# Will this change to a Trainium2 kernel pass its check?

The kernel runs 3 model parts in a row (ditl, mixerb, mamba370) on the 8 cores of one Trainium2 chip. It is written with Tile and Bass and kept as a source tree under src/, which a build step joins into one file. The check builds it, runs it in the instruction-level simulator with the race detector on, and compares the outputs with a reference. The source before the change passes.

## The change

~~~diff
--- a/src/ditl/loads.py
+++ b/src/ditl/loads.py
@@ -7,8 +7,8 @@
     for load in (
         (sb("d.condb"), [(sb("d.condb")[:], ins["ditl_cond"][:, :].rearrange("o (p f) -> (o p) f", f=1))]),
         tile(0),
+        tile(1),
         (sb("d.wmod01"), [(sb("d.wmod01")[:], wmod[:, 0:4])]),
-        tile(1),
         tile(2),
         tile(3),
     ):
@@ -18,10 +18,8 @@
         (rows[0:1, :], ctx.row("ditl_b_q")),
         (rows[1:2, :], ctx.row("ditl_b_k")),
         (rows[2:10, :], ctx.rows("ditl_b_up")),
-    ]), (sb("d.bmodb"), [
-        (sb("d.bmodb")[:, 0:2], ins["ditl_b_mod"][0:2048].rearrange("(v p k) -> p v k", v=2, k=8)),
-        (sb("d.bmodb")[:, 2:4], ins["ditl_b_mod"][3072:5120].rearrange("(v k p) -> p v k", v=2, p=128)),
-    ])])
+        (rows[10:26, :], ins["ditl_b_mod"][3072:5120].rearrange("(o p) -> o p", p=128)),
+    ]), (sb("d.bmodb"), [(sb("d.bmodb")[:], ins["ditl_b_mod"][0:2048].rearrange("(v p k) -> p v k", v=2, k=8))])])
     burst([(sb("d.w" + n), [(sb("d.w" + n)[:], ins["ditl_w_" + n][:, :].rearrange("(p k) f -> p k f", k=8))]) for n in ("q", "k", "v")])
     bmod = ins["ditl_b_mod"][:].rearrange("(o v p) -> o v p", o=1, p=1024)
     burst([
--- a/src/ditl/mod.py
+++ b/src/ditl/mod.py
@@ -15,10 +15,11 @@
     return ctx.exchange.gather(
         ctx.sb("d.modg")[0:8, 2048 * c : 2048 * c + 2048], ctx.sb("d.modrow")[0:128:32, c, :], "R g f -> S R (g f)")
 def bias(ctx):
-    nc, raw, cols = ctx.nc, ctx.sb("d.bmodb"), ctx.sb("d.bmodc")
-    for v in range(2):
-        nc.vector.tensor_copy(cols[:, 2 * v], raw[:, 2 * v])
-        nc.vector.tensor_single_scalar(cols[:, 2 * v + 1], raw[:, 2 * v + 1], 1.0, OP.add)
+    nc, cols, vec = ctx.nc, ctx.sb("d.bmodc"), ctx.sb("d.vec.cols")
+    nc.vector.tensor_copy(cols[:, 0], ctx.sb("d.bmodb")[:, 0])
+    nc.vector.tensor_single_scalar(cols[:, 1], ctx.sb("d.bmodb")[:, 1], 1.0, OP.add)
+    nc.gpsimd.tensor_copy(cols[:, 2], vec[:, 10:18])
+    nc.gpsimd.tensor_single_scalar(cols[:, 3], vec[:, 18:26], 1.0, OP.add)
 def columns(ctx, bank, dst, second):
     nc, sb = ctx.nc, ctx.sb
     b = ctx.bank(bank, (P, 2, 8), F32, "modc")
--- a/src/ditl/plan.py
+++ b/src/ditl/plan.py
@@ -3,7 +3,7 @@
 from src.common.types import BF16, F32, P
 def regions():
     r = Region
-    return vectors.regions("d.vec", 10, "start", "d.norm", "d.ffn") + [
+    return vectors.regions("d.vec", 26, "start", "d.norm", "d.ffn") + [
         *(r(f"d.in{m}", (P, 1024), BF16, "start", "d.norm") for m in range(4)),
         r("d.condb", (P, 1), BF16, "start", "start"),
         r("d.cond", (P, 2), F32, "start", "start"),
@@ -13,7 +13,7 @@
         r("d.modrow", (P, 3, 512), BF16, "start", "d.attn"),
         r("d.modg", (8, 6144), BF16, "start", "d.ffn"),
         r("d.bmod", (1, 2, 1024), BF16, "start", "d.ffn"),
-        r("d.bmodb", (P, 4, 8), BF16, "start", "d.norm"),
+        r("d.bmodb", (P, 2, 8), BF16, "start", "d.norm"),
         r("d.bmodc", (P, 4, 8), F32, "d.norm", "d.attn"),
         r("d.mod01", (P, 16), F32, "d.norm", "d.norm"),
         r("d.mod34", (P, 16), F32, "d.attn", "d.proj"),
--- a/src/ditl/scores.py
+++ b/src/ditl/scores.py
@@ -10,10 +10,7 @@
         warm.fill(ctx, fill)
         nmax = sb("d.nmax")[:, 4 * h + m : 4 * h + m + 1]
         nc.vector.tensor_reduce(nmax, bank[:], AX.X, OP.max, negate=True)
-        if h == 0:
-            nc.scalar.activation(sb("d.dmax")[:, h, m], sb("c.ident")[:], ACT.Copy, scale=nmax)
-        else:
-            nc.gpsimd.tensor_single_scalar(sb("d.dmax")[:, h, m], sb("c.ident")[:], nmax, OP.mult)
+        nc.gpsimd.tensor_single_scalar(sb("d.dmax")[:, h, m], sb("c.ident")[:], nmax, OP.mult)
 def exponentials(ctx, h):
     nc, sb = ctx.nc, ctx.sb
     for n in range(4):
--- a/src/mamba370/loads.py
+++ b/src/mamba370/loads.py
@@ -11,8 +11,10 @@
         pieces.append((rows[8 + 4 * f : 12 + 4 * f, :], taps[:, 2048 + 128 * f : 2176 + 128 * f]))
     cols = [(sb("s.hcolb")[0:P:32, i : i + 1], ins["mamba370_" + n][:].rearrange("(p o) -> p o", o=1)) for i, n in enumerate(("dt_bias", "a_log"))]
     return [(rows, pieces), (sb("s.skip4"), [(sb("s.skip4")[:], ctx.row("mamba370_skip"))]), (sb("s.hcolb"), cols)]
+def out(ctx):
+    ctx.stream.burst([(ctx.sb("s.wo"), [(ctx.sb("s.wo")[:], ctx.tiles(ctx.ins["mamba370_w_o"][:, :]))])])
 def weights(ctx, hold=None):
-    ins, sb, w = ctx.ins, ctx.sb, ctx.sb("s.w")
+    ins, w = ctx.ins, ctx.sb("s.w")
     pid = ctx.stream.pid(ctx.nc.sync)
     ctx.stream.burst([
         (w, [
@@ -21,6 +23,5 @@
             (w[:, :, PUT:GATE], ctx.tiles(ins["mamba370_w_u"][:, 2048:2304])),
             (w[:, :, GATE:DT], ctx.tiles(ins["mamba370_w_z"][:, :])),
         ]),
-        (sb("s.wo"), [(sb("s.wo")[:], ctx.tiles(ins["mamba370_w_o"][:, :]))]),
     ], hold=hold)
 
--- a/src/mamba370/plan.py
+++ b/src/mamba370/plan.py
@@ -6,11 +6,11 @@
     r = Region
     return vectors.regions("s.vec", 26, EARLY, "d.out", "s.proj") + [
         r("s.w", (P, 8, 776), BF16, SINCE, "s.scan"),
-        r("s.wo", (P, 2, 1024), BF16, SINCE, "s.out"),
-        r("s.skip4", (1, 4), BF16, EARLY, "d.out"),
-        r("s.skiprow", (1, 256), BF16, EARLY, "d.out"),
+        r("s.wo", (P, 2, 1024), BF16, "d.ffn", "s.out"),
+        r("s.skip4", (1, 4), BF16, EARLY, "m.tok0"),
+        r("s.skiprow", (1, 256), BF16, EARLY, "m.tok0"),
         r("s.skip", (P, 2), F32, EARLY, "s.scan"),
-        r("s.hcolb", (P, 2), BF16, EARLY, "d.out"),
+        r("s.hcolb", (P, 2), BF16, EARLY, "m.tok0"),
         r("s.hcol", (P, 4), F32, EARLY, "s.scan"),
         r("s.wdt", (P, 8, P), BF16, EARLY, "s.scan"),
         r("s.diag", (P, 16, P), BF16, EARLY, "s.scan"),
--- a/src/mamba370/prep.py
+++ b/src/mamba370/prep.py
@@ -1,4 +1,3 @@
-from src.common import vectors
 from src.common.types import ACT, F32, OP, P
 from src.mamba370.config import DT
 def weights(ctx):
@@ -10,28 +9,29 @@
         nc.vector.tensor_tensor(w[:, k, 0 : DT + 4], w[:, k, 0 : DT + 4], w[:, 6 + k, 0 : DT + 4], OP.add)
         nc.vector.tensor_single_scalar(wo[:, k], wo[:, k], vec[:, 24 + k : 25 + k], OP.mult)
     nc.vector.tensor_copy(sb("s.wdt")[:, :, 0:P:32], w[:, :, DT : DT + 4])
+def constants(ctx):
+    nc, sb, neg = ctx.nc, ctx.sb, ctx.sb("s.neg")
+    nc.gpsimd.memset(sb("s.hcolb")[:], 0.0)
+    nc.gpsimd.memset(neg[:], 0.0)
+    nc.gpsimd.affine_select(out=neg[:], in_=neg[:], pattern=[[1, P]], compare_op=OP.is_ge, fill=-1e30, base=0, channel_multiplier=-1)
+    nc.gpsimd.memset(sb("s.minus")[:], -1.0)
+    nc.gpsimd.memset(sb("s.onesf")[:], 1.0)
+    nc.gpsimd.memset(sb("s.u")[:, :, 0:4], 0.0)
+    nc.gpsimd.memset(sb("s.wdt")[:], 0.0)
 def taps(ctx):
     nc, sb = ctx.nc, ctx.sb
     for i in range(16):
         nc.gpsimd.tensor_scalar(sb("s.diag")[:, i], sb("c.ident")[:], sb("s.vec.cols")[:, i : i + 1], 0.5, OP.mult, OP.mult)
-    nc.gpsimd.memset(sb("s.u")[:, :, 0:4], 0.0)
-    nc.gpsimd.memset(sb("s.wdt")[:], 0.0)
-def heads(ctx, bank):
+def heads(ctx):
     nc, sb = ctx.nc, ctx.sb
-    vectors.columns(ctx, "s.vec", bank)
-    neg, hcol, skip = sb("s.neg"), sb("s.hcol"), sb("s.skiprow")
-    nc.gpsimd.memset(neg[:], 0.0)
-    nc.gpsimd.affine_select(out=neg[:], in_=neg[:], pattern=[[1, P]], compare_op=OP.is_ge, fill=-1e30, base=0, channel_multiplier=-1)
+    nc.scalar.activation(sb("s.hcol")[:, 2:3], sb("s.hcolb")[:, 1:2], ACT.Exp)
+    nc.vector.tensor_copy(sb("s.hcol")[:, 0:1], sb("s.hcolb")[:, 0:1])
     nc.vector.tensor_copy(sb("s.eye")[:], sb("c.ident")[:, 0:P:32])
-    nc.vector.memset(sb("s.minus")[:], -1.0)
-    nc.vector.memset(sb("s.onesf")[:], 1.0)
-    nc.vector.memset(hcol[:], 0.0)
-    for h in range(4):
-        nc.vector.tensor_copy(hcol[32 * h : 32 * h + 1, 0:2], sb("s.hcolb")[32 * h : 32 * h + 1, :])
-    nc.scalar.activation(hcol[:, 2:3], hcol[:, 1:2], ACT.Exp)
-    nc.vector.tensor_copy(skip[:].rearrange("p (h e) -> p h e", e=64), sb("s.skip4")[:].unsqueeze(2).to_broadcast([1, 4, 64]))
+def skip(ctx, bank):
+    nc, sb, row = ctx.nc, ctx.sb, ctx.sb("s.skiprow")
+    nc.vector.tensor_copy(row[:].rearrange("p (h e) -> p h e", e=64), sb("s.skip4")[:].unsqueeze(2).to_broadcast([1, 4, 64]))
     b = ctx.bank(bank, (P, 2), F32, "skip")
     for f in range(2):
-        nc.tensor.matmul(b[:, f : f + 1], skip[:, 128 * f : 128 * f + 128], sb("c.ones")[0:1, 0:1], start=True, stop=True)
+        nc.tensor.matmul(b[:, f : f + 1], row[:, 128 * f : 128 * f + 128], sb("c.ones")[0:1, 0:1], start=True, stop=True)
     nc.vector.tensor_copy(sb("s.skip")[:], b[:])
 
--- a/src/mamba370/proj.py
+++ b/src/mamba370/proj.py
@@ -1,6 +1,6 @@
 from src.common.types import ACT, F32, OP, P
 from src.mamba370.config import GATE
-U_BANKS, CONV_BANKS, Z_BANK = {2: 1, 3: 2, 0: 3, 1: 1}, {2: 4, 3: 5, 0: 4, 1: 5}, 6
+U_BANKS, CONV_BANKS, Z_BANK = {2: 1, 3: 2, 0: 3, 1: 4}, {2: 5, 3: 6, 0: 4, 1: 5}, 6
 def moving(ctx, k):
     return ctx.sb("s.nG")[:, :, k, :].rearrange("p r (a i) -> p a r i", a=2)
 def multiply(ctx, out, weights):
--- a/src/mamba370/scan.py
+++ b/src/mamba370/scan.py
@@ -1,5 +1,5 @@
 from src.common.types import ACT, BF16, F32, OP, P
-RUN_BANKS, LINK_BANK, V_BANK, MIX_BANKS = (0, 1, 2, 3), 4, 5, (6, 4)
+RUN_BANKS, LINK_BANK, V_BANK, MIX_BANKS = (0, 1, 2, 3), 4, 5, (4, 5)
 def exponents(ctx):
     nc, sb = ctx.nc, ctx.sb
     run, neg, minus = sb("s.runT"), sb("s.neg"), sb("s.minus")
--- a/src/mixerb/plan.py
+++ b/src/mixerb/plan.py
@@ -2,8 +2,8 @@
 from src.common.arena import Region
 from src.common.types import BF16, F32, P
 from src.mixerb.config import BLOCKS, COLS
-SMALL, SINCE = "start", "d.ffn"
-DOWN_SINCE = {0: "d.ffn", 1: "d.ffn"}
+SMALL = "start"
+UP_SINCE, DOWN_SINCE = {0: "start", 1: "d.ffn"}, {0: "d.proj", 1: "d.ffn"}
 def regions():
     r = Region
     out = [
@@ -16,14 +16,14 @@
         out += [
             r(f"m.g{n}", (P, COLS), BF16, SMALL, tok),
             r(f"m.b{n}", (P, COLS), BF16, SMALL, tok),
-            r(f"m.wtu{n}", (P, 2, 384), BF16, SINCE, tok),
-            r(f"m.wtd{n}", (P, 3, P), BF16, SINCE, tok),
+            r(f"m.wtu{n}", (P, 2, 384), BF16, UP_SINCE[n], tok),
+            r(f"m.wtd{n}", (P, 3, P), BF16, UP_SINCE[n], tok),
             r(f"m.btd{n}", (1, P), BF16, SMALL, tok),
-            r(f"m.wup{n}", (P, 6, 768), BF16, SINCE, ch),
+            r(f"m.wup{n}", (P, 6, 768), BF16, UP_SINCE[n], ch),
             r(f"m.wdn{n}", (P, 6, 768), BF16, DOWN_SINCE[n], ch),
             r(f"m.bdn{n}", (1, 768), BF16, SMALL, ch),
             r(f"m.bc{n}", (P, 6), BF16, SMALL, "m.tok0"),
-            r(f"m.bup{n}", (P, 6), F32, SINCE, ch),
+            r(f"m.bup{n}", (P, 6), F32, "d.ffn", ch),
             r(f"m.st{n}", (P, 2, 6), F32, tok, ch),
             r(f"m.mv{n}", (P, 4), F32, tok, tok),
             r(f"m.mw{n}", (P, 4), F32, tok, ch),
--- a/src/schedule.py
+++ b/src/schedule.py
@@ -27,6 +27,7 @@
     ditl_loads.first(ctx)
     nc.scalar.preload_act_table(ACT.Exp)
     consts.build(ctx)
+    mamba_prep.constants(ctx)
     fold.build(ctx)
     mod.silu(ctx)
     ex.open([sb("d.modg")])
@@ -35,7 +36,8 @@
     ditl_loads.proj(ctx)
     ditl_loads.up(ctx)
     ctx.stream.burst(mamba_loads.small(ctx) + mixer_loads.small(ctx, 0) + mixer_loads.small(ctx, 1))
-    warm.fill(ctx, 16)
+    mixer_loads.up(ctx, 0)
+    warm.fill(ctx, 14)
     norm_in.stats(ctx)
     norm_in.normalize(ctx)
     vectors.columns(ctx, "d.vec", 2)
@@ -43,10 +45,14 @@
     mod.columns(ctx, 1, sb("d.mod01"), 0)
     warm.fill(ctx, 4)
     project = qkv.Project(ctx)
+    ex.open([sb("d.modg")])
     for k in range(8):
         norm_in.transpose(ctx, k)
         if k > 2:
             project.add(k - 3)
+    mod.partial(ctx, 1, 3, nc.scalar.copy)
+    mod.partial(ctx, 2, 4, nc.scalar.copy)
+    ex.arrive(mod.gather(ctx, 1) + mod.gather(ctx, 2), [sb("d.modg")])
     for k in range(5, 8):
         project.add(k)
     project.finish()
@@ -55,11 +61,7 @@
     warm.fill(ctx, 3)
     scores.maxima(ctx, 0, 0)
     scores.maxima(ctx, 1, 0)
-    ex.open([sb("d.modg")])
     scores.exponentials(ctx, 0)
-    mod.partial(ctx, 1, 5, nc.vector.tensor_copy)
-    mod.partial(ctx, 2, 6, nc.vector.tensor_copy)
-    ex.arrive(mod.gather(ctx, 1) + mod.gather(ctx, 2), [sb("d.modg")])
     scores.exponentials(ctx, 1)
     attend.values(ctx, 0)
     ex.open([sb("d.mixG")])
@@ -70,30 +72,32 @@
     mod.state_rows(ctx, 5, sb("d.mod2"))
     mod.columns(ctx, 6, sb("d.mod34"), 1)
     proj.own_rows(ctx, 3)
-    warm.fill(ctx, 5, sb("d.mixT")[:])
+    warm.fill(ctx, 3, sb("d.mixT")[:])
 def ditl_feed_forward(ctx):
     nc, sb, ex = ctx.nc, ctx.sb, ctx.exchange
     ditl_loads.down(ctx, proj.project(ctx))
+    mixer_loads.down(ctx, 0)
     norm_mid.normalize(ctx)
     ex.open([sb("d.h2G")])
     warm.fill(ctx, 4)
     norm_mid.send(ctx)
     warm.fill(ctx, 1, sb("d.n2S")[:, 7].rearrange("p k t -> p (k t)"))
     mod.all_rows(ctx, (3, 4), sb("d.mod5"))
-    mamba_prep.heads(ctx, 6)
+    vectors.columns(ctx, "s.vec", 6)
+    mamba_prep.heads(ctx)
     nc.scalar.preload_act_table(ACT.Gelu_apprx_tanh)
-    warm.fill(ctx, 8)
+    warm.fill(ctx, 5)
     begun = up.up(ctx)
     ditl_out.fold(ctx)
     mamba_prep.taps(ctx)
-    mixer_loads.up(ctx, 0, begun)
-    mixer_loads.down(ctx, 0)
-    mixer_loads.up(ctx, 1)
+    mixer_loads.up(ctx, 1, begun)
+    mixer_loads.down(ctx, 1)
+    mamba_loads.out(ctx)
     ex.open([sb("d.partG")])
     down.down(ctx)
     mixer_prep.turn(ctx, 0, 6)
     mixer_prep.fold(ctx, 0, 6)
-    warm.fill(ctx, 4)
+    warm.fill(ctx, 3)
     ex.open([sb("m.xG0"), sb("m.hG0"), sb("d.y0G")], sems=3)
     ditl_out.finish(ctx)
 def mixer(ctx):
@@ -110,15 +114,15 @@
             ex.arrive(ditl_out.send(ctx, 2), [sb("d.y0G")], sem=2)
             mixer_prep.turn(ctx, 1, 4)
             mixer_prep.fold(ctx, 1, 4)
+            mamba_prep.skip(ctx, 4)
         else:
             mamba_prep.weights(ctx)
-        warm.fill(ctx, 11, h[:])
+        warm.fill(ctx, 5, h[:])
         begun = token.up(ctx, n)
         banks = token.down(ctx, n)
         channel.normalize(ctx, n, banks)
         if n == 0:
-            mixer_loads.down(ctx, 1, begun)
-            mamba_loads.weights(ctx)
+            mamba_loads.weights(ctx, begun)
         else:
             ditl_out.store(ctx)
         warm.fill(ctx, 8)
@@ -141,33 +145,34 @@
     ex.arrive(mamba_norm.send(ctx, 0), [sb("s.nG")], block=True)
     channel.fold_rows(ctx, 1, 2)
     ex.arrive(mixer_out.send(ctx, 1), [sb("m.y1G")], sem=1)
-    warm.fill(ctx, 13, sb("s.nT")[:].rearrange("p k t -> p (k t)"))
+    warm.fill(ctx, 6, sb("s.nT")[:].rearrange("p k t -> p (k t)"))
     steps.start(ctx)
     nc.scalar.preload_act_table(ACT.Exp)
     mamba_proj.features(ctx, 2)
     mamba_proj.features(ctx, 3)
+    mamba_proj.conv(ctx, 2)
     steps.run(ctx)
     mamba_proj.features(ctx, 0)
-    mamba_proj.conv(ctx, 2)
     mamba_proj.conv(ctx, 3)
     mamba_proj.features(ctx, 1)
+    exponents = scan.exponents(ctx)
+    steps.columns(ctx)
     mamba_proj.conv(ctx, 0)
-    steps.columns(ctx)
-    exponents = scan.exponents(ctx)
+    scan.fade(ctx, 0, exponents)
     mamba_proj.conv(ctx, 1)
-    scan.fade(ctx, 0, exponents)
+    scan.link(ctx)
     scan.fade(ctx, 1, exponents)
-    scan.link(ctx)
-    mamba_proj.gate(ctx, 0)
     scan.scaled_values(ctx)
     scan.weigh(ctx, 0)
+    mamba_proj.gate(ctx, 0)
     scan.weigh(ctx, 1)
     scan.fade(ctx, 2, exponents)
-    scan.fade(ctx, 3, exponents)
     scan.mix(ctx, 0)
     mamba_proj.gate(ctx, 1)
+    scan.fade(ctx, 3, exponents)
     scan.weigh(ctx, 2)
     scan.weigh(ctx, 3)
+    warm.fill(ctx, 4)
     scan.mix(ctx, 1)
     mixer_out.store(ctx)
     ex.open([sb("s.partG0"), sb("s.partG1")], sems=2)
~~~

## Review

The diff changes MIX_BANKS to (4, 5) in src/mamba370/scan.py and reorders the calls exponents, fade, link, scaled_values, weigh and mix in src/schedule.py. This look at scan.py is to show which banks and tiles each of those functions writes and reads, and on which engines.

~~~text
$ cat -n src/mamba370/scan.py | sed -n '1,75p'
1	from src.common.types import ACT, BF16, F32, OP, P
2	RUN_BANKS, LINK_BANK, V_BANK, MIX_BANKS = (0, 1, 2, 3), 4, 5, (6, 4)
3	def exponents(ctx):
4	    nc, sb = ctx.nc, ctx.sb
5	    run, neg, minus = sb("s.runT"), sb("s.neg"), sb("s.minus")
6	    banks = [ctx.bank(b, (P, 384), F32, "runb") for b in RUN_BANKS]
7	    for at, src, masked in ((slice(0, 256), slice(0, 256), slice(0, 128)), (slice(256, 384), slice(128, 256), slice(256, 384))):
8	        for h, bank in enumerate(banks):
9	            row = slice(32 * h, 32 * h + 1)
10	            nc.tensor.matmul(bank[:, at], minus[row, :], run[row, src], start=True, stop=False)
11	        for bank in banks:
12	            nc.tensor.matmul(bank[:, masked], sb("c.ident")[:], neg[:], start=False, stop=True)
13	    return banks
14	def fade(ctx, h, banks):
15	    for a, at in ((0, slice(0, 256)), (1, slice(256, 384))):
16	        ctx.nc.scalar.activation(ctx.sb("s.fade")[:, h, at], banks[h][:, at], ACT.Exp, bias=ctx.sb("s.col")[:, a, 4 + h : 5 + h])
17	def link(ctx):
18	    nc, sb = ctx.nc, ctx.sb
19	    put, get = sb("s.uT")[:, 2], sb("s.uT")[:, 3]
20	    bank = ctx.bank(LINK_BANK, (P, 384), F32, "link")
21	    nc.tensor.matmul(bank[:, 0:256], put[:, 0:128], get, start=True, stop=True)
22	    nc.tensor.matmul(bank[:, 256:384], put[:, 128:256], get[:, 128:256], start=True, stop=True)
23	    nc.vector.tensor_copy(sb("s.link")[:], bank[:])
24	def scaled_values(ctx):
25	    nc, sb = ctx.nc, ctx.sb
26	    bank = ctx.bank(V_BANK, (P, 2, 256), BF16, "vT")
27	    for a in range(2):
28	        for f in range(2):
29	            nc.tensor.transpose(bank[:, a, 128 * f : 128 * f + 128], sb("s.uT")[:, f, 128 * a : 128 * a + 128], sb("c.ident")[:])
30	    split = lambda ap: ap.rearrange("p t (h e) -> p t h e", e=64)
31	    nc.vector.tensor_tensor(split(sb("s.vd")[:]), split(bank[:]), sb("s.col")[:, :, 0:4].unsqueeze(3).to_broadcast([P, 2, 4, 64]), OP.mult)
32	def weigh(ctx, h):
33	    fade = ctx.sb("s.fade")[:, h]
34	    ctx.nc.vector.tensor_tensor(fade, fade, ctx.sb("s.link")[:], OP.mult)
35	def mix(ctx, f):
36	    nc, sb = ctx.nc, ctx.sb
37	    fades, vd = sb("s.fade"), sb("s.vd")
38	    bank = ctx.bank(MIX_BANKS[f], (P, 256), F32, "mix")
39	    for q in range(2):
40	        h, e = 2 * f + q, slice(64 * q, 64 * q + 64)
41	        src = slice(64 * h, 64 * h + 64)
42	        nc.tensor.matmul(bank[e, :], vd[:, 0, src], fades[:, h, 0:256], start=True, stop=False)
43	        nc.tensor.matmul(bank[e, 128:256], vd[:, 1, src], fades[:, h, 256:384], start=False, stop=True)
44	    nc.vector.scalar_tensor_tensor(sb("s.mix")[:, f], sb("s.uT")[:, f], sb("s.skip")[:, f : f + 1], bank[:], OP.mult, OP.add)
45	    nc.vector.scalar_tensor_tensor(sb("s.gm")[:, f], sb("s.gate")[:, f], 0.5, sb("s.mix")[:, f], OP.mult, OP.mult)
46	    nc.scalar.activation(sb("s.gm2")[:, f], sb("s.gm")[:, f], ACT.Square)
~~~

scan.py shows exponents filling banks 0 to 3 (lines 2 and 6), fade reading s.col on the scalar engine (line 16), and minus sliced at rows 32h (line 10). The diff now calls steps.columns after scan.exponents. This look at src/mamba370/steps.py, named by steps.start, steps.run and steps.columns in the diff, asks which bank each step uses.

~~~text
$ cat -n src/mamba370/steps.py | sed -n '1,50p'
1	from src.common.types import ACT, F32, OP, P
2	from src.mamba370.proj import multiply
3	BANK = 0
4	def start(ctx):
5	    nc, sb = ctx.nc, ctx.sb
6	    t, hcol = sb("s.tmp"), sb("s.hcol")
7	    bank = ctx.bank(BANK, (P, 256), F32, "dt")
8	    multiply(ctx, bank[:], sb("s.wdt"))
9	    nc.scalar.activation(t[:, 0], bank[:], ACT.Abs, bias=hcol[:, 0:1])
10	    nc.scalar.activation(t[:, 1], t[:, 0], ACT.Exp, scale=-1.0)
11	    nc.scalar.activation(t[:, 2], t[:, 1], ACT.Ln, bias=1.0)
12	    nc.vector.tensor_scalar(t[:, 3], bank[:], hcol[:, 0:1], 0.0, OP.add, OP.max)
13	def run(ctx):
14	    nc, sb = ctx.nc, ctx.sb
15	    dt, t = sb("s.dtT"), sb("s.tmp")
16	    nc.vector.tensor_tensor(dt[:], t[:, 3], t[:, 2], OP.add)
17	    nc.vector.tensor_single_scalar(t[:, 0], dt[:], sb("s.hcol")[:, 2:3], OP.mult)
18	    nc.vector.tensor_tensor_scan(sb("s.runT")[:], sb("s.onesf")[:], t[:, 0], 0.0, OP.mult, OP.add)
19	def columns(ctx):
20	    nc, sb = ctx.nc, ctx.sb
21	    bank = ctx.bank(BANK, (P, 2, 8), F32, "col")
22	    for a in range(2):
23	        for i, src in enumerate((sb("s.dtT"), sb("s.runT"))):
24	            nc.tensor.matmul(bank[:, a, 4 * i : 4 * i + 4], src[:, 128 * a : 128 * a + 128], sb("s.eye")[:], start=True, stop=True)
25	    nc.vector.tensor_copy(sb("s.col")[:], bank[:])
~~~

steps.py line 3 puts steps.columns in bank 0, and RUN_BANKS also contains bank 0, which fade(0) still has to read after steps.columns in the new order; fade also needs s.col from line 25. Where is ctx.bank defined, and which other lines call it?

~~~text
$ grep -rnE 'def bank|_BANK|BANKS|\.bank\(|s\.eye|s\.hcolb?"' src
src/ditl/down.py:1:BANKS = (4, 5, 6, 0)
src/ditl/down.py:7:            bank, at = ctx.bank(BANKS[2 * a + c], name="down"), slice(512 * c, 512 * c + 512)
src/ditl/proj.py:4:    b, rows = ctx.bank(bank, name="own"), sb("d.rows")[:].rearrange("t (b j n) -> t j b n", j=2, n=128)
src/ditl/proj.py:14:        bank, b = ctx.bank(1 + c, name="o"), slice(2 * c, 2 * c + 2)
src/ditl/norm_in.py:25:    bank = ctx.bank(3 + k % 4, (P, 512), BF16, "xT")
src/ditl/mod.py:9:    b = ctx.bank(bank, name="modp")
src/ditl/mod.py:24:    b = ctx.bank(bank, (P, 2, 8), F32, "modc")
src/ditl/mod.py:33:    b = ctx.bank(bank, name="modr")
src/ditl/mod.py:43:        b, at = ctx.bank(bank, name="modr"), slice(512 * c, 512 * c + 512)
src/ditl/norm_mid.py:11:        bank = ctx.bank(4 + half, (P, 2, P), BF16, "n2T")
src/ditl/up.py:2:BANKS = (0, 1, 2, 3)
src/ditl/up.py:7:        bank = ctx.bank(BANKS[f % 4], name="up")
src/ditl/scores.py:3:S_BANKS = ((3, 4, 5, 6), (0, 1, 2, 3))
src/ditl/scores.py:4:T_BANKS = ((4, 5, 6, 0), (1, 2, 3, 4))
src/ditl/scores.py:8:        bank = ctx.bank(S_BANKS[h][m], name="s")
src/ditl/scores.py:20:        bank = ctx.bank(T_BANKS[h][n], name="sT")
src/ditl/attend.py:4:    av, recip = ctx.bank(5 + h, (P, 4, 65), F32, "av"), sb("d.recip")[:, h]
src/ditl/attend.py:12:    bank = ctx.bank(0, (P, 4, P), BF16, "mixT")
src/ditl/qkv.py:5:        self.q, self.k, self.v = ctx.bank(0, name="q"), ctx.bank(1, name="k"), ctx.bank(2, (P, 4, P), F32, "v")
src/ditl/out.py:9:    bank = ctx.bank(1, name="ff")
src/mixerb/channel.py:4:HT_BANK, UP_BANKS, DOWN_BANKS, FOLD_BANK = 4, (0, 1, 2, 3), (4, 0), 1
src/mixerb/channel.py:16:    bank = ctx.bank(HT_BANK, (P, 6, P), BF16, "hT")
src/mixerb/channel.py:23:        bank = ctx.bank(UP_BANKS[f % 4], (P, P), name="up")
src/mixerb/channel.py:36:        bank = ctx.bank(DOWN_BANKS[j], name="dn")
src/mixerb/channel.py:44:    bank = ctx.bank(FOLD_BANK, name="xx")
src/mixerb/channel.py:49:    out, cols = ctx.bank(bank, name="xr"), ctx.sb(f"m.partG{n}")[:].rearrange("p j (b n) -> p b j n", n=128)
src/mixerb/token.py:3:U_BANKS, X_BANKS = (0, 1, 2, 3, 4, 0), (5, 6)
src/mixerb/token.py:9:        bank = ctx.bank(U_BANKS[i], name="tu")
src/mixerb/token.py:17:    banks = [ctx.bank(b, name="x") for b in X_BANKS]
src/mixerb/prep.py:17:    b = ctx.bank(bank, (P, 6), F32, "bup")
src/common/norm.py:8:    both = ctx.bank(bank, (P, 4), F32, "join")
src/common/warm.py:5:    bank, ones = ctx.bank(BANK, name="warm"), ctx.sb("c.ones")
src/common/arena.py:41:    def bank(self, index, shape=(P, 512), dtype=F32, name="bank"):
src/common/vectors.py:8:    b = ctx.bank(bank, (P, n), BF16, "vec")
src/common/context.py:9:    def bank(self, *args, **kwargs):
src/common/context.py:10:        return self.arena.bank(*args, **kwargs)
src/mamba370/proj.py:3:U_BANKS, CONV_BANKS, Z_BANK = {2: 1, 3: 2, 0: 3, 1: 1}, {2: 4, 3: 5, 0: 4, 1: 5}, 6
src/mamba370/proj.py:10:    bank = ctx.bank(U_BANKS[f], (P, 256), F32, "u")
src/mamba370/proj.py:15:    bank = ctx.bank(CONV_BANKS[f], (P, 256), F32, "conv")
src/mamba370/proj.py:22:    bank = ctx.bank(Z_BANK, (P, 256), F32, "z")
(65 lines in all)
~~~

The grep places the definition of bank at src/common/arena.py line 41, with context.py line 10 forwarding; the printed listing is cut at 40 of its 65 lines, inside src/mamba370/proj.py, so it does not show where s.eye, s.hcol and s.hcolb are used. This look asks what a second bank call on index 0 does to the previous tile of that bank, and how SBUF regions are placed.

~~~text
$ cat -n src/common/arena.py | sed -n '1,60p'
1	from src.common.types import F32, P, PSUM, size_of
2	LIMIT = 207 * 1024
3	BANK = 2048
4	class Region:
5	    def __init__(self, name, shape, dtype, first, last):
6	        self.name, self.shape, self.dtype, self.first, self.last = name, list(shape), dtype, first, last
7	        n = size_of(dtype)
8	        for d in shape[1:]:
9	            n *= d
10	        self.bytes = (n + 63) // 64 * 64
11	        self.offset = None
12	def pack(regions, stages):
13	    index = {s: i for i, s in enumerate(stages)}
14	    placed, top = [], 0
15	    for r in sorted(regions, key=lambda r: -r.bytes):
16	        a, b = index[r.first], index[r.last]
17	        assert a <= b, r.name
18	        busy = sorted((q.offset, q.offset + q.bytes) for q in placed if index[q.first] <= b and a <= index[q.last])
19	        at = 0
20	        for lo, hi in busy:
21	            if at + r.bytes <= lo:
22	                break
23	            at = max(at, hi)
24	        r.offset = at
25	        placed.append(r)
26	        top = max(top, at + r.bytes)
27	    assert top <= LIMIT, f"the plan needs {top} bytes of SBUF"
28	    return top
29	class Arena:
30	    def __init__(self, sbuf, psum, regions, stages):
31	        self.sbuf, self.psum = sbuf, psum
32	        self.used = pack(regions, stages)
33	        self.regions = {r.name: r for r in regions}
34	        assert len(self.regions) == len(regions), "two regions with one name"
35	        self.tiles, self.count = {}, 0
36	    def __getitem__(self, name):
37	        if name not in self.tiles:
38	            r = self.regions[name]
39	            self.tiles[name] = self.sbuf.tile(r.shape, r.dtype, name=name.replace(".", "_"), tag=name, offset=r.offset)
40	        return self.tiles[name]
41	    def bank(self, index, shape=(P, 512), dtype=F32, name="bank"):
42	        self.count += 1
43	        tag = f"{name}{self.count}"
44	        return self.psum.tile(list(shape), dtype, name=tag, tag=tag, offset=index * BANK)
45	def open_pools(stack, tc):
46	    sbuf = stack.enter_context(tc.tile_pool(name="arena", bufs=1))
47	    psum = stack.enter_context(tc.tile_pool(name="banks", bufs=1, space=PSUM))
48	    return sbuf, psum
~~~

arena.py lines 41 to 44 give every bank call a new tag at the fixed offset index times BANK, so "runb" and "col" of bank 0 are two tiles over the same bytes. Where does the Tile library decide what happens to an older tile when a newer one overlaps it, and when the older one counts as released?

~~~text
$ grep -rnE 'overlap|[Dd]eadlock|release.*(tile|slot|pool)|after.*release' docs
(library or docs, not printed)
~~~

The grep pointed to docs/trainium-docs/programming-models/02-tile.md lines 48 and 62 for tiles placed by offset, and line 246 for releases that depend on all accessors. This look there asks what happens when an old tile is read after a newer overlapping tile was written, as fade 0 would do after steps.columns.

~~~text
$ cat -n docs/trainium-docs/programming-models/02-tile.md | sed -n '46,68p'
(library or docs, not printed)
~~~

02-tile.md lines 46 to 68 say that the first write of a tile placed by offset waits for the last use of tiles written earlier on its bytes, and, at line 62, that the compile ends in a deadlock where a single instruction writes a tile and also reads a different tile placed on those bytes. This look at src/schedule.py, the file of the diff's last hunk, asks how the old order placed steps.columns against scan.exponents, and whether any wait or scope in those lines separates them.

~~~text
$ cat -n src/schedule.py | sed -n '118,182p'
118	        channel.normalize(ctx, n, banks)
119	        if n == 0:
120	            mixer_loads.down(ctx, 1, begun)
121	            mamba_loads.weights(ctx)
122	        else:
123	            ditl_out.store(ctx)
124	        warm.fill(ctx, 8)
125	        ex.open([sb(f"m.partG{n}")])
126	        channel.up(ctx, n)
127	        channel.quarter(ctx, n, banks)
128	        channel.down(ctx, n)
129	        if n:
130	            nc.scalar.preload_act_table_set("natural_log_exp_and_others")
131	        warm.fill(ctx, 9, sb(f"m.part{n}")[:, 1])
132	        ex.open([sb("m.xG1"), sb("m.hG1")] if n == 0 else [sb("s.nG"), sb("m.y1G")], sems=2)
133	        x = channel.fold(ctx, n)
134	        if n == 0:
135	            xb = sb("m.xb")
136	            nc.scalar.copy(xb[:], x[:, 0:384])
137	    return x
138	def mamba(ctx, x):
139	    nc, sb, ex = ctx.nc, ctx.sb, ctx.exchange
140	    mamba_norm.normalize(ctx, x)
141	    ex.arrive(mamba_norm.send(ctx, 0), [sb("s.nG")], block=True)
142	    channel.fold_rows(ctx, 1, 2)
143	    ex.arrive(mixer_out.send(ctx, 1), [sb("m.y1G")], sem=1)
144	    warm.fill(ctx, 13, sb("s.nT")[:].rearrange("p k t -> p (k t)"))
145	    steps.start(ctx)
146	    nc.scalar.preload_act_table(ACT.Exp)
147	    mamba_proj.features(ctx, 2)
148	    mamba_proj.features(ctx, 3)
149	    steps.run(ctx)
150	    mamba_proj.features(ctx, 0)
151	    mamba_proj.conv(ctx, 2)
152	    mamba_proj.conv(ctx, 3)
153	    mamba_proj.features(ctx, 1)
154	    mamba_proj.conv(ctx, 0)
155	    steps.columns(ctx)
156	    exponents = scan.exponents(ctx)
157	    mamba_proj.conv(ctx, 1)
158	    scan.fade(ctx, 0, exponents)
159	    scan.fade(ctx, 1, exponents)
160	    scan.link(ctx)
161	    mamba_proj.gate(ctx, 0)
162	    scan.scaled_values(ctx)
163	    scan.weigh(ctx, 0)
164	    scan.weigh(ctx, 1)
165	    scan.fade(ctx, 2, exponents)
166	    scan.fade(ctx, 3, exponents)
167	    scan.mix(ctx, 0)
168	    mamba_proj.gate(ctx, 1)
169	    scan.weigh(ctx, 2)
170	    scan.weigh(ctx, 3)
171	    scan.mix(ctx, 1)
172	    mixer_out.store(ctx)
173	    ex.open([sb("s.partG0"), sb("s.partG1")], sems=2)
174	    mamba_out.partial(ctx)
175	    ex.open([sb("s.y2G")])
176	    mamba_out.finish(ctx)
177	    mamba_out.send(ctx)
178	    mamba_out.store(ctx)
~~~

schedule.py lines 155 and 156 put steps.columns before scan.exponents in the old order, with no scope between them; the diff reverses that. The second open hazard is SBUF space, since arena.py line 27 asserts a limit before anything is lowered and m.wup0 now lives from "start". Which ditl regions live in each stage?

~~~text
$ grep -rnE ' r\(f?"|\(r\(f?"|vectors.regions' src/ditl/plan.py
6:    return vectors.regions("d.vec", 10, "start", "d.norm", "d.ffn") + [
7:        *(r(f"d.in{m}", (P, 1024), BF16, "start", "d.norm") for m in range(4)),
8:        r("d.condb", (P, 1), BF16, "start", "start"),
9:        r("d.cond", (P, 2), F32, "start", "start"),
10:        r("d.sc", (P, 32), BF16, "start", "d.attn"),
11:        r("d.wmod01", (P, 4, 512), BF16, "start", "start"),
12:        r("d.wmod25", (P, 8, 512), BF16, "start", "d.attn"),
13:        r("d.modrow", (P, 3, 512), BF16, "start", "d.attn"),
14:        r("d.modg", (8, 6144), BF16, "start", "d.ffn"),
15:        r("d.bmod", (1, 2, 1024), BF16, "start", "d.ffn"),
16:        r("d.bmodb", (P, 4, 8), BF16, "start", "d.norm"),
17:        r("d.bmodc", (P, 4, 8), F32, "d.norm", "d.attn"),
18:        r("d.mod01", (P, 16), F32, "d.norm", "d.norm"),
19:        r("d.mod34", (P, 16), F32, "d.attn", "d.proj"),
20:        r("d.mod2", (P, 512), F32, "d.attn", "d.proj"),
21:        r("d.mod5", (P, 1024), BF16, "d.attn", "d.ffn"),
22:        r("d.bv", (1, P), BF16, "start", "d.qkv"),
23:        r("d.bo", (1, 1024), BF16, "start", "d.proj"),
24:        r("d.bdn", (1, 1024), BF16, "start", "d.out"),
25:        r("d.wq", (P, 8, P), BF16, "start", "d.qkv"),
26:        r("d.wk", (P, 8, P), BF16, "start", "d.qkv"),
27:        r("d.wv", (P, 8, P), BF16, "start", "d.qkv"),
28:        r("d.wo", (P, 8, 1024), BF16, "start", "d.proj"),
29:        r("d.wup", (P, 8, 1024), BF16, "start", "d.ffn"),
30:        r("d.wdn", (P, 8, 1024), BF16, "start", "d.ffn"),
31:        r("d.st", (P, 4, 2, 6), F32, "start", "d.norm"),
32:        r("d.mv", (P, 4, 2), F32, "start", "d.norm"),
33:        r("d.rs", (P, 2, 4), F32, "start", "d.norm"),
34:        r("d.hT", (P, 8, 512), BF16, "d.norm", "d.qkv"),
35:        r("d.qT", (P, 2, 512), BF16, "start", "d.attn"),
36:        r("d.kT", (P, 512), BF16, "d.qkv", "d.attn"),
37:        r("d.v", (P, 4, 2, 65), BF16, "d.qkv", "d.attn"),
38:        r("d.nmax", (P, 8), F32, "d.attn", "d.attn"),
39:        r("d.dmax", (P, 2, 4, P), BF16, "d.attn", "d.attn"),
40:        r("d.pT", (P, 8, 512), BF16, "d.attn", "d.attn"),
41:        r("d.recip", (P, 2, 4), F32, "d.attn", "d.attn"),
42:        r("d.mixn", (P, 4, P), BF16, "d.attn", "d.attn"),
43:        r("d.mixT", (P, 512), BF16, "d.attn", "d.attn"),
44:        r("d.mixG", (P, 8, 64), BF16, "start", "d.proj"),
45:        r("d.rows", (64, 1024), BF16, "start", "d.attn"),
(53 lines in all)
~~~

For the SBUF question of arena.py line 27, the mamba370 and mixerb regions are also needed. Which mamba370 regions have which shapes and stages, beside those printed in the diff for src/mamba370/plan.py?

~~~text
$ grep -rnE 'r\(f?"|EARLY|SINCE' src/mamba370/plan.py
4:EARLY, SINCE = "start", "m.tok0"
7:    return vectors.regions("s.vec", 26, EARLY, "d.out", "s.proj") + [
8:        r("s.w", (P, 8, 776), BF16, SINCE, "s.scan"),
9:        r("s.wo", (P, 2, 1024), BF16, SINCE, "s.out"),
10:        r("s.skip4", (1, 4), BF16, EARLY, "d.out"),
11:        r("s.skiprow", (1, 256), BF16, EARLY, "d.out"),
12:        r("s.skip", (P, 2), F32, EARLY, "s.scan"),
13:        r("s.hcolb", (P, 2), BF16, EARLY, "d.out"),
14:        r("s.hcol", (P, 4), F32, EARLY, "s.scan"),
15:        r("s.wdt", (P, 8, P), BF16, EARLY, "s.scan"),
16:        r("s.diag", (P, 16, P), BF16, EARLY, "s.scan"),
17:        r("s.neg", (P, P), BF16, EARLY, "s.scan"),
18:        r("s.eye", (P, 4), F32, EARLY, "s.scan"),
19:        r("s.minus", (P, P), F32, EARLY, "s.scan"),
20:        r("s.onesf", (P, 256), F32, EARLY, "s.scan"),
21:        r("s.st", (P, 8), F32, "s.proj", "s.out"),
22:        r("s.sq", (P, 512), F32, "s.proj", "s.scan"),
23:        r("s.n", (P, 384), BF16, "s.proj", "s.scan"),
24:        r("s.nT", (P, 6, 32), BF16, "s.proj", "s.scan"),
25:        r("s.nG", (P, 8, 6, 32), BF16, "start", "s.scan"),
26:        r("s.u", (P, 4, 260), BF16, EARLY, "s.scan"),
27:        r("s.th", (P, 6, 256), BF16, "s.proj", "s.scan"),
28:        r("s.uT", (P, 4, 256), BF16, "s.proj", "s.scan"),
29:        r("s.gate", (P, 2, 256), BF16, "s.proj", "s.scan"),
30:        r("s.dtT", (P, 256), F32, "s.proj", "s.scan"),
31:        r("s.tmp", (P, 4, 256), F32, "s.proj", "s.scan"),
32:        r("s.runT", (P, 256), F32, "s.proj", "s.scan"),
33:        r("s.col", (P, 2, 8), F32, "s.proj", "s.scan"),
34:        r("s.link", (P, 384), BF16, "s.scan", "s.scan"),
35:        r("s.fade", (P, 4, 384), BF16, "s.scan", "s.scan"),
36:        r("s.vd", (P, 2, 256), BF16, "s.scan", "s.scan"),
37:        r("s.mix", (P, 2, 256), F32, "s.scan", "s.scan"),
38:        r("s.gm", (P, 2, 256), BF16, "s.scan", "s.out"),
39:        r("s.gm2", (P, 2, 256), BF16, "s.scan", "s.out"),
40:        r("s.part", (P, 2056), BF16, "s.out", "s.out"),
41:        r("s.partG0", (P, 1032), BF16, "start", "s.out"),
42:        r("s.partG1", (P, 1024), BF16, "start", "s.out"),
43:        r("s.y2", (P, 512), BF16, "s.out", "s.out"),
44:        r("s.y2G", (P, 2, 1024), BF16, "start", "s.out"),
~~~

The two greps gave ditl regions to line 45 and mamba370 regions to line 44; the ditl list was cut at 40 lines of 53. Summed from them, start-stage regions stand well below the 207 * 1024 limit so far. This look at src/mixerb/plan.py, in the diff, asks how many bytes m.wup0, m.wtu0 and m.wtd0 add, moved to "start".

~~~text
$ cat -n src/mixerb/plan.py | sed -n '1,60p'
1	from src.common import vectors
2	from src.common.arena import Region
3	from src.common.types import BF16, F32, P
4	from src.mixerb.config import BLOCKS, COLS
5	SMALL, SINCE = "start", "d.ffn"
6	DOWN_SINCE = {0: "d.ffn", 1: "d.ffn"}
7	def regions():
8	    r = Region
9	    out = [
10	        r("m.shift", (P, 3, P), BF16, "start", "s.out"),
11	        r("m.sel", (P, 2, P), BF16, "start", "m.tok1"),
12	    ]
13	    for n in BLOCKS:
14	        tok, ch = f"m.tok{n}", f"m.ch{n}"
15	        out += vectors.regions(f"m.vec{n}", 21, SMALL, "m.tok0", ch)
16	        out += [
17	            r(f"m.g{n}", (P, COLS), BF16, SMALL, tok),
18	            r(f"m.b{n}", (P, COLS), BF16, SMALL, tok),
19	            r(f"m.wtu{n}", (P, 2, 384), BF16, SINCE, tok),
20	            r(f"m.wtd{n}", (P, 3, P), BF16, SINCE, tok),
21	            r(f"m.btd{n}", (1, P), BF16, SMALL, tok),
22	            r(f"m.wup{n}", (P, 6, 768), BF16, SINCE, ch),
23	            r(f"m.wdn{n}", (P, 6, 768), BF16, DOWN_SINCE[n], ch),
24	            r(f"m.bdn{n}", (1, 768), BF16, SMALL, ch),
25	            r(f"m.bc{n}", (P, 6), BF16, SMALL, "m.tok0"),
26	            r(f"m.bup{n}", (P, 6), F32, SINCE, ch),
27	            r(f"m.st{n}", (P, 2, 6), F32, tok, ch),
28	            r(f"m.mv{n}", (P, 4), F32, tok, tok),
29	            r(f"m.mw{n}", (P, 4), F32, tok, ch),
30	            r(f"m.c{n}", (P, COLS), F32, tok, tok),
31	            r(f"m.h{n}", (P, COLS), BF16, tok, tok),
32	            r(f"m.hG{n}", (P, 2, 2, COLS), BF16, "start", tok),
33	            r(f"m.xG{n}", (P, 2, 2, COLS), BF16, "start", tok),
34	            r(f"m.u{n}", (P, 3, 2, COLS), BF16, tok, tok),
35	            r(f"m.h2{n}", (P, 2, COLS), BF16, tok, ch),
36	            r(f"m.hT{n}", (P, 6, P), BF16, ch, ch),
37	            r(f"m.hid{n}", (P, 6, P), BF16, ch, ch),
38	            r(f"m.xq{n}", (P, 2, COLS), F32, ch, ch),
39	            r(f"m.part{n}", (P, 2, COLS), BF16, ch, ch),
40	            r(f"m.partG{n}", (P, 2, COLS), BF16, "start", ch),
41	        ]
42	    return out + [
43	        r("m.xb", (P, COLS), BF16, "m.ch0", "m.tok1"),
44	        r("m.y1", (P, COLS), BF16, "m.ch1", "s.out"),
45	        r("m.y1r", (P, 512), BF16, "m.ch1", "s.out"),
46	        r("m.y1G", (P, 2, 768), BF16, "start", "s.scan"),
47	    ]
~~~

The ditl region list was cut after line 45 of src/ditl/plan.py. This look asks what the remaining ditl regions weigh and in which stages they live, so that the start-stage sum against the limit of arena.py line 2 can be completed on the ditl side.

~~~text
$ cat -n src/ditl/plan.py | sed -n '45,62p'
45	        r("d.rows", (64, 1024), BF16, "start", "d.attn"),
46	        r("d.xown", (P, 512), F32, "d.attn", "d.proj"),
47	        r("d.x1", (P, 512), F32, "d.proj", "d.out"),
48	        r("d.st2", (P, 2, 6), F32, "d.proj", "d.proj"),
49	        r("d.mv2", (P, 4), F32, "d.proj", "d.proj"),
50	        r("d.n2", (P, 512), BF16, "d.proj", "d.proj"),
51	        r("d.n2T", (P, 8, 64), BF16, "d.proj", "d.proj"),
52	        r("d.n2S", (P, 8, 8, 32), BF16, "d.proj", "d.ffn"),
53	        r("d.h2G", (P, 8, 8, 32), BF16, "start", "d.ffn"),
54	        r("d.hid", (P, 8, 256), BF16, "d.ffn", "d.ffn"),
55	        r("d.part", (P, 2, 1024), BF16, "d.ffn", "d.out"),
56	        r("d.partG", (P, 2, 1024), BF16, "start", "d.out"),
57	        r("d.y0", (P, 512), BF16, "d.out", "m.tok0"),
58	        r("d.y0G", (P, 4, 2, 512), BF16, "start", "m.ch0"),
59	    ]
~~~

The mixerb and ditl lines left COLS unprinted; with 11520 bytes for m.wup0, m.wtu0 and m.wtd0 added, the start stage likely fits but constants are unread. The earlier grep also pointed to 02-tile.md line 206 on written orders that cannot run. What do the lines around it say of a slot freed only by a later instruction?

~~~text
$ cat -n docs/trainium-docs/programming-models/02-tile.md | sed -n '192,250p'
(library or docs, not printed)
~~~

Line 206 of 02-tile.md answered the question for engines whose order tc.manual_schedule fixes: the compile ends in a deadlock where the slot awaited by one instruction is freed only by another written after it on its own engine. Line 246 ties a tile's release to its accessors. Lines read in steps.py, scan.py, arena.py and schedule.py give a cycle over PSUM bank 0; SBUF placement was summed only in part. Does the build refuse the changed kernel for that cycle?

## Verdict

1. The change calls steps.columns after scan.exponents; src/schedule.py lines 155-156 had it before.
2. steps.py lines 3 and 21 put "col" in PSUM bank 0. scan.py lines 2 and 6 put the first "runb" tile in bank 0 too. arena.py lines 41-44 make each a separate tile at offset index * BANK. 02-tile.md line 48 makes the first write of a tile placed by offset wait for the last use of tiles written earlier on its bytes.
3. Before: "col" was written and copied to s.col (steps.py line 25), then "runb" took bank 0. fade(0) read both afterwards, so the waits ran one way.
4. Now: the matmul into "col" (steps.py line 24) waits for the last use of "runb", which is fade(0) at scan.py line 16. That activation takes its bias from s.col, written by the copy at steps.py line 25, which needs the matmul. The three wait on each other.
5. SBUF: arena.py line 27 would refuse first. The start-stage regions read, with 11520 bytes added for m.wup0, m.wtu0 and m.wtd0, sum likely to about 182 KB in decimal units against 211968 bytes, if COLS is 384. Vector and constant regions and packing gaps were not read; open, but likely fits.
6. Open: the moved exchange of d.modg, the s.hcolb memset against its load, and the new load order. These likely matter less, because the cycle should stop the build.

Forecast: deadlock.

## The check

~~~text
tile_stack_ditl_mixerb_mamba370.py: 42 modules, 1307 lines
E   concourse.bass_interp.DeadlockException: Deadlock detected!
E   Tile col135_1650 (needed by I-1651, InstMatmult from src/mamba370/steps.py:24) is waiting for a slot of tag 'col135' (without tag= or offset=, a tile's tag is its name) of pool 'banks' (bufs=1); live tiles on the bytes of that tag's free slots: runb131_1630.
E   If tiles on the same bytes must be live at the same time, give one of them other bytes, for example with offset= or a larger ring window.
Core 0 deadlocked waiting for tile slot col135_1650 (space=PSUM, bytes=262144, tag=Some("col135_banks_98")) in I-1651
(cores stuck: [0]; every core's waits and its program are in check.log)
1 failed
~~~

## Finding the cause

The build stopped for the cycle: col135 waits for a slot held by live runb131, at steps.py line 24. One possible cure that keeps the new order is another PSUM bank for steps.columns. This look at src/mamba370/proj.py, whose banks the diff moved, asks how long features, conv and gate hold banks 4, 5 and 6 around the new place of steps.columns.

~~~text
$ cat -n src/mamba370/proj.py | sed -n '1,40p'
1	from src.common.types import ACT, F32, OP, P
2	from src.mamba370.config import GATE
3	U_BANKS, CONV_BANKS, Z_BANK = {2: 1, 3: 2, 0: 3, 1: 4}, {2: 5, 3: 6, 0: 4, 1: 5}, 6
4	def moving(ctx, k):
5	    return ctx.sb("s.nG")[:, :, k, :].rearrange("p r (a i) -> p a r i", a=2)
6	def multiply(ctx, out, weights):
7	    for k in range(6):
8	        ctx.nc.tensor.matmul(out, weights[:, k], moving(ctx, k), start=k == 0, stop=k == 5)
9	def features(ctx, f):
10	    bank = ctx.bank(U_BANKS[f], (P, 256), F32, "u")
11	    multiply(ctx, bank[:], ctx.sb("s.w")[:, :, 128 * f : 128 * f + 128])
12	    ctx.nc.vector.tensor_copy(ctx.sb("s.u")[:, f, 4:260], bank[:])
13	def conv(ctx, f):
14	    nc, u, th = ctx.nc, ctx.sb("s.u"), ctx.sb("s.th")
15	    bank = ctx.bank(CONV_BANKS[f], (P, 256), F32, "conv")
16	    for j in range(4):
17	        nc.tensor.matmul(bank[:], ctx.sb("s.diag")[:, 4 * f + j], u[:, f, 1 + j : 257 + j], start=j == 0, stop=j == 3)
18	    nc.scalar.activation(th[:, f], bank[:], ACT.Tanh)
19	    nc.vector.scalar_tensor_tensor(ctx.sb("s.uT")[:, f], th[:, f], 1.0, bank[:], OP.add, OP.mult)
20	def gate(ctx, f):
21	    nc, th = ctx.nc, ctx.sb("s.th")
22	    bank = ctx.bank(Z_BANK, (P, 256), F32, "z")
23	    multiply(ctx, bank[:], ctx.sb("s.w")[:, :, GATE + 128 * f : GATE + 128 * f + 128])
24	    nc.scalar.activation(th[:, 4 + f], bank[:], ACT.Tanh, scale=0.5)
25	    nc.vector.scalar_tensor_tensor(ctx.sb("s.gate")[:, f], th[:, 4 + f], 1.0, bank[:], OP.add, OP.mult)
~~~

This look at src/schedule.py as changed asks in which order the calls stand between scan.exponents and scan.mix, so that a bank whose tile is finished before steps.columns can be chosen for it.

~~~text
$ cat -n src/schedule.py | sed -n '142,180p'
142	def mamba(ctx, x):
143	    nc, sb, ex = ctx.nc, ctx.sb, ctx.exchange
144	    mamba_norm.normalize(ctx, x)
145	    ex.arrive(mamba_norm.send(ctx, 0), [sb("s.nG")], block=True)
146	    channel.fold_rows(ctx, 1, 2)
147	    ex.arrive(mixer_out.send(ctx, 1), [sb("m.y1G")], sem=1)
148	    warm.fill(ctx, 6, sb("s.nT")[:].rearrange("p k t -> p (k t)"))
149	    steps.start(ctx)
150	    nc.scalar.preload_act_table(ACT.Exp)
151	    mamba_proj.features(ctx, 2)
152	    mamba_proj.features(ctx, 3)
153	    mamba_proj.conv(ctx, 2)
154	    steps.run(ctx)
155	    mamba_proj.features(ctx, 0)
156	    mamba_proj.conv(ctx, 3)
157	    mamba_proj.features(ctx, 1)
158	    exponents = scan.exponents(ctx)
159	    steps.columns(ctx)
160	    mamba_proj.conv(ctx, 0)
161	    scan.fade(ctx, 0, exponents)
162	    mamba_proj.conv(ctx, 1)
163	    scan.link(ctx)
164	    scan.fade(ctx, 1, exponents)
165	    scan.scaled_values(ctx)
166	    scan.weigh(ctx, 0)
167	    mamba_proj.gate(ctx, 0)
168	    scan.weigh(ctx, 1)
169	    scan.fade(ctx, 2, exponents)
170	    scan.mix(ctx, 0)
171	    mamba_proj.gate(ctx, 1)
172	    scan.fade(ctx, 3, exponents)
173	    scan.weigh(ctx, 2)
174	    scan.weigh(ctx, 3)
175	    warm.fill(ctx, 4)
176	    scan.mix(ctx, 1)
177	    mixer_out.store(ctx)
178	    ex.open([sb("s.partG0"), sb("s.partG1")], sems=2)
179	    mamba_out.partial(ctx)
180	    ex.open([sb("s.y2G")])
~~~

One more bank could be held by the warm-up tile that warm.fill allocates at src/common/warm.py line 5. Which index does BANK name there, and which other lines of src/ set a bank constant of that form?

~~~text
$ grep -rnE '^BANK|\bBANK\b' src
src/ditl/down.py:1:BANKS = (4, 5, 6, 0)
src/ditl/up.py:2:BANKS = (0, 1, 2, 3)
src/common/warm.py:1:BANK = 7
src/common/warm.py:5:    bank, ones = ctx.bank(BANK, name="warm"), ctx.sb("c.ones")
src/common/arena.py:3:BANK = 2048
src/common/arena.py:44:        return self.psum.tile(list(shape), dtype, name=tag, tag=tag, offset=index * BANK)
src/mamba370/steps.py:3:BANK = 0
src/mamba370/steps.py:7:    bank = ctx.bank(BANK, (P, 256), F32, "dt")
src/mamba370/steps.py:21:    bank = ctx.bank(BANK, (P, 2, 8), F32, "col")
~~~

proj.py lines 3, 15 and 22 show bank 6 held by conv(3) before schedule.py line 158 and taken next by gate(0) at line 167; warm.py line 1 uses bank 7; mix uses banks 4 and 5 after the change. Bank 6 is thus open to "col" at line 159. Does the kernel pass with "col" in bank 6 and the new call order kept?

The message names tile col135, needed by the matmul of src/mamba370/steps.py line 24, which waits for bytes that live tile runb131 holds. steps.py lines 3 and 21 put "col" in PSUM bank 0, and scan.py lines 2 and 6 put the first "runb" there. The change moved steps.columns behind scan.exponents (src/schedule.py lines 158-159), so "runb" now comes first and must be released before "col" is written. Its last reader is fade(0) at schedule.py line 161, whose activation (scan.py line 16) takes its bias from s.col. That tile is written by the copy at steps.py line 25, which reads "col". The matmul waits for fade(0), fade(0) for the copy, and the copy for the matmul. Before the change, columns ran first and the waits had one direction.

~~~diff
--- a/src/mamba370/steps.py
+++ b/src/mamba370/steps.py
@@ -1,6 +1,6 @@
 from src.common.types import ACT, F32, OP, P
 from src.mamba370.proj import multiply
-BANK = 0
+BANK, COL_BANK = 0, 6
 def start(ctx):
     nc, sb = ctx.nc, ctx.sb
     t, hcol = sb("s.tmp"), sb("s.hcol")
@@ -18,7 +18,7 @@
     nc.vector.tensor_tensor_scan(sb("s.runT")[:], sb("s.onesf")[:], t[:, 0], 0.0, OP.mult, OP.add)
 def columns(ctx):
     nc, sb = ctx.nc, ctx.sb
-    bank = ctx.bank(BANK, (P, 2, 8), F32, "col")
+    bank = ctx.bank(COL_BANK, (P, 2, 8), F32, "col")
     for a in range(2):
         for i, src in enumerate((sb("s.dtT"), sb("s.runT"))):
             nc.tensor.matmul(bank[:, a, 4 * i : 4 * i + 4], src[:, 128 * a : 128 * a + 128], sb("s.eye")[:], start=True, stop=True)
~~~

The build should get past the slot wait, because "col" in bank 6 waits for the readers of conv(3), which come earlier and need nothing from s.col, and gate(0) takes bank 6 after the copy to s.col. The run and the comparison likely pass; the other moved loads and exchanges were not read to the end.

~~~text
tile_stack_ditl_mixerb_mamba370.py: 42 modules, 1307 lines
Relative error of output 0 in the simulator: 2.565e-03
Relative error of output 1 in the simulator: 4.797e-03
Relative error of output 2 in the simulator: 6.528e-03
1 passed
~~~

The fix was run again with one part left out at a time (lines of the changed kernel):
- src/mamba370/steps.py:3: needed; without it: E   NameError: name 'COL_BANK' is not defined
- src/mamba370/steps.py:21: needed; without it: E   concourse.bass_interp.DeadlockException: Deadlock detected!

## Why

In src/schedule.py the change calls steps.columns after scan.exponents, while both still use PSUM bank 0: "col" through BANK in src/mamba370/steps.py, the first "runb" through RUN_BANKS in src/mamba370/scan.py. The matmul into "col" (steps.py line 24) waited for the bytes of live tile runb131. That tile was still to be read by fade(0), whose bias is s.col, which the copy at steps.py line 25 fills from "col": a circle of waits. Tile's scheduler stopped the build there. With "col" in bank 6 and the new call order kept, the check passed; without the edit of line 21 a deadlock came back.

Sharing bank 0 held when "col" came before "runb", and failed when "runb" came first and its reader needed s.col; with "col" in bank 6, the latter order held.

Read before the verdict: src/mamba370/scan.py:1-75, src/mamba370/steps.py:1-50, src/common/arena.py:1-60, docs/trainium-docs/programming-models/02-tile.md:46-68, src/schedule.py:118-182, src/mixerb/plan.py:1-60, src/ditl/plan.py:45-62, docs/trainium-docs/programming-models/02-tile.md:192-250.
